# Will this change to a Trainium2 kernel pass its check?

The kernel runs 3 model parts in a row (opt350, modernb, gemma1b) on the 8 cores of one Trainium2 chip. It is written with Tile and Bass and kept as a source tree under src/, which a build step joins into one file. The check builds it, runs it in the instruction-level simulator with the race detector on, and compares the outputs with a reference. The source before the change passes.

## The change

~~~diff
--- a/src/common/consts.py
+++ b/src/common/consts.py
@@ -42,7 +42,7 @@
         self._select(whole[:], [[-1, P]], 0, 1, ALU.is_ge, MASKED)
         for b in range(2):
             for half in range(2):
-                self.nc.vector.tensor_copy(out=t[64 * half : 64 * half + 64, b], in_=whole[64 * b : 64 * b + 64])
+                self.nc.gpsimd.tensor_copy(out=t[64 * half : 64 * half + 64, b], in_=whole[64 * b : 64 * b + 64])
         return t
     def group_sum(self):
         one = self._tile("group_one", [P, 16])
@@ -50,7 +50,7 @@
             self._select(one[:], [[-1, 16]], -16 * k, 1, ALU.not_equal, 1.0)
         t = self._tile("group_sum", [P, 4, 64])
         for g in range(4):
-            self.nc.vector.tensor_copy(out=t[:, g, 16 * g : 16 * g + 16], in_=one[:])
+            self.nc.gpsimd.tensor_copy(out=t[:, g, 16 * g : 16 * g + 16], in_=one[:])
         return t
     def combine(self, name, m, weights):
         t = self._tile(name, [P, P], dtype=F32)
@@ -58,6 +58,6 @@
             self._select(t[:], [[-1, P]], m * k, 1, ALU.not_equal, 1.0)
         for j, w in enumerate(weights):
             part = t[m * j : m * (j + 1)]
-            self.nc.vector.tensor_scalar(out=part, in0=part, scalar1=w, scalar2=None, op0=ALU.mult)
+            self.nc.gpsimd.tensor_scalar(out=part, in0=part, scalar1=w, scalar2=None, op0=ALU.mult)
         return t
 
--- a/src/gemma1b/load.py
+++ b/src/gemma1b/load.py
@@ -49,11 +49,11 @@
             nc.vector.tensor_scalar(out=small[name][rows, cols], in0=ps[rows, cols], scalar1=1.0, scalar2=None, op0=ALU.add)
         yield FREE
     twice = A.work("g_twice", [P, 1], F32)
-    nc.vector.tensor_scalar(out=twice[:], in0=ctx.consts.core[:], scalar1=2.0, scalar2=None, op0=ALU.mult)
+    nc.real.gpsimd.tensor_scalar(out=twice[:], in0=ctx.consts.core[:], scalar1=2.0, scalar2=None, op0=ALU.mult)
     index = A.small.tile([P, SEQ, 4], F32, name="g_index", bufs=1)
     nc.real.gpsimd.iota(index[:], pattern=[[-1, SEQ], [-32, 4]], base=0, channel_multiplier=1, allow_small_or_imprecise_dtypes=True)
     own = small["own"] = A.small.tile([P, SEQ, 4], BF16, name="g_own", bufs=1)
-    nc.vector.tensor_scalar(out=own[:], in0=index[:], scalar1=twice[:], scalar2=None, op0=ALU.is_equal)
+    nc.real.gpsimd.tensor_scalar(out=own[:], in0=index[:], scalar1=twice[:], scalar2=None, op0=ALU.is_equal)
     yield
 def transpose_keys(ctx):
     yield ctx.stream.need("g_k")
--- a/src/modernb/tables.py
+++ b/src/modernb/tables.py
@@ -21,13 +21,13 @@
     nc.vector.tensor_copy(out=t[:, 2], in_=ps[:, 1])
     return t
 def windowed(ctx, name, gap):
-    nc = ctx.nc
+    nc = ctx.nc.real
     t = ctx.arena.small.tile(list(gap.shape), BF16, name=name, bufs=1)
-    nc.vector.tensor_tensor(out=gap[:], in0=gap[:], in1=gap[:], op=ALU.mult)
-    nc.vector.tensor_scalar(out=t[:], in0=gap[:], scalar1=float(REACH**2), scalar2=MASKED, op0=ALU.is_gt, op1=ALU.mult)
+    nc.gpsimd.tensor_tensor(out=gap[:], in0=gap[:], in1=gap[:], op=ALU.mult)
+    nc.gpsimd.tensor_scalar(out=t[:], in0=gap[:], scalar1=float(REACH**2), scalar2=MASKED, op0=ALU.is_gt, op1=ALU.mult)
     return t
 def window(ctx, s):
-    nc, A = ctx.nc, ctx.arena
+    nc, A = ctx.nc.real, ctx.arena
     gap = A("m_gap" + s.name)
     first, step = (0, 16.0) if s.block == 0 else (128, 32.0)
     iota = lambda ap, pattern, base: nc.gpsimd.iota(ap, pattern=pattern, base=base, channel_multiplier=1, allow_small_or_imprecise_dtypes=True)
@@ -35,12 +35,12 @@
     for h in range(2):
         iota(gap[:, 128 * (h + 1) : 128 * (h + 2)], [[-32, 8], [-1, 16]], first - 128 - 16 * h)
     here = A.work("m_here", [32, 1], F32)
-    nc.vector.tensor_scalar(out=here[:], in0=ctx.consts.core[:32], scalar1=step, scalar2=None, op0=ALU.mult)
-    nc.vector.tensor_scalar(out=gap[:], in0=gap[:], scalar1=here[:], scalar2=None, op0=ALU.add)
+    nc.gpsimd.tensor_scalar(out=here[:], in0=ctx.consts.core[:32], scalar1=step, scalar2=None, op0=ALU.mult)
+    nc.gpsimd.tensor_scalar(out=gap[:], in0=gap[:], scalar1=here[:], scalar2=None, op0=ALU.add)
     return windowed(ctx, f"m_window{s.name}", gap)
 def fast_window(ctx):
     gap = ctx.arena("m_gapf")
-    ctx.nc.gpsimd.iota(gap[:], pattern=[[0, 4], [-1, FAST_KEYS]], base=1, channel_multiplier=2, allow_small_or_imprecise_dtypes=True)
+    ctx.nc.real.gpsimd.iota(gap[:], pattern=[[0, 4], [-1, FAST_KEYS]], base=1, channel_multiplier=2, allow_small_or_imprecise_dtypes=True)
     return windowed(ctx, "m_windowf", gap)
 def picks(ctx):
     out = {}
~~~

## Review

The change moves table building in consts.py, load.py and tables.py from the vector engine to gpsimd, partly through nc.real. This read opens src/common/consts.py: which engine object does self.nc hold, and which tiles do the moved copies read and write?

~~~text
$ cat -n src/common/consts.py | sed -n '1,70p'
1	import numpy as np
2	from concourse import bass
3	from src.common.base import ALU, BF16, F32, MASKED, P
4	class Consts:
5	    def __init__(self, ctx):
6	        self.nc, self.arena = ctx.nc.real, ctx.arena
7	        self.ident = self._ident()
8	        self.ones = self.arena.small.tile([P, P], BF16, name="ones", bufs=1)
9	        self.nc.gpsimd.memset(self.ones[:], 1.0)
10	    def core_number(self):
11	        self.pid = self.nc.gpsimd.partition_id()
12	        table = self.nc.inline_tensor(np.arange(8, dtype=np.float32).reshape(8, 1), name="core_numbers")
13	        self.core = self.arena.small.tile([P, 1], F32, name="core", bufs=1)
14	        self.nc.gpsimd.dma_start(out=self.core[:], in_=table[bass.ds(self.pid, 1), :].to_broadcast([P, 1]))
15	    def masks(self):
16	        self.half_pick, self.half_mask = self.half_select(), self.half_causal()
17	        self.group = self.group_sum()
18	        self.row_pick = self._tile("row_pick", [6, 6, 64])
19	        self._select(self.row_pick[:], [[-1, 6], [0, 64]], 0, 1, ALU.not_equal, 1.0)
20	        self.same32 = self.combine("same32", 32, [0.25] * 4)
21	        self.same64 = self.combine("same64", 64, [0.5] * 2)
22	    def _tile(self, name, shape, value=0.0, dtype=BF16):
23	        t = self.arena.small.tile(list(shape), dtype, name=name, bufs=1)
24	        self.nc.gpsimd.memset(t[:], value)
25	        return t
26	    def _select(self, ap, pattern, base, mult, op, fill):
27	        self.nc.gpsimd.affine_select(out=ap, in_=ap, pattern=pattern, compare_op=op, fill=fill, base=base, channel_multiplier=mult)
28	    def _ident(self):
29	        t = self._tile("ident", [P, P])
30	        self._select(t[:], [[-1, P]], 0, 1, ALU.not_equal, 1.0)
31	        return t
32	    def half_select(self):
33	        t = self.arena("half_pick")
34	        self.nc.gpsimd.memset(t[:], 0.0)
35	        for b in range(2):
36	            for half in range(2):
37	                self._select(t[:, b, 64 * b : 64 * b + 64], [[-1, 64]], -64 * half, 1, ALU.not_equal, 1.0)
38	        return t
39	    def half_causal(self):
40	        whole, t = self.arena("causal"), self.arena("half_causal")
41	        self.nc.gpsimd.memset(whole[:], 0.0)
42	        self._select(whole[:], [[-1, P]], 0, 1, ALU.is_ge, MASKED)
43	        for b in range(2):
44	            for half in range(2):
45	                self.nc.vector.tensor_copy(out=t[64 * half : 64 * half + 64, b], in_=whole[64 * b : 64 * b + 64])
46	        return t
47	    def group_sum(self):
48	        one = self._tile("group_one", [P, 16])
49	        for k in range(8):
50	            self._select(one[:], [[-1, 16]], -16 * k, 1, ALU.not_equal, 1.0)
51	        t = self._tile("group_sum", [P, 4, 64])
52	        for g in range(4):
53	            self.nc.vector.tensor_copy(out=t[:, g, 16 * g : 16 * g + 16], in_=one[:])
54	        return t
55	    def combine(self, name, m, weights):
56	        t = self._tile(name, [P, P], dtype=F32)
57	        for k in range(1 - P // m, P // m):
58	            self._select(t[:], [[-1, P]], m * k, 1, ALU.not_equal, 1.0)
59	        for j, w in enumerate(weights):
60	            part = t[m * j : m * (j + 1)]
61	            self.nc.vector.tensor_scalar(out=part, in0=part, scalar1=w, scalar2=None, op0=ALU.mult)
62	        return t
~~~

In consts.py line 6 self.nc is ctx.nc.real, and the moved instructions at lines 45, 53 (copies) and 61 (a tensor_scalar) touch causal, half_causal, group_one, group_sum and the combine tiles. This read opens src/modernb/tables.py: which tiles do window, windowed and fast_window use, and who calls them?

~~~text
$ cat -n src/modernb/tables.py | sed -n '1,75p'
1	from concourse import bass
2	from src.common.base import ALU, BF16, F32, MASKED, P
3	from src.common.lanes import FREE
4	from src.modernb.config import FAST_KEYS, REACH, SETS
5	def load_rope(ctx):
6	    pool = ctx.nc.real.gpsimd
7	    for s in SETS[:2]:
8	        first, raw = 0 if s.block == 0 else 128, ctx.arena(f"m_raw{s.name}")
9	        pool.memset(raw[:], 0.0)
10	        for n, name in enumerate(("cos", "sin")):
11	            src = ctx.ins[f"modernb_{name}"][first : first + 8 * s.own, :].rearrange("(s t) c -> s t c", s=8)
12	            pool.dma_start(out=raw[: s.own, n], in_=src[bass.ds(ctx.consts.pid, 1)].rearrange("o t c -> (o t) c"))
13	def rope(ctx, s):
14	    nc, A, raw = ctx.nc, ctx.arena, ctx.arena(f"m_raw{s.name}")
15	    ps = A.bank([96, 2, 32])
16	    for j in range(3):
17	        nc.tensor.matmul(out=ps[32 * j : 32 * j + 32], lhsT=ctx.consts.ident[:32, :32], rhs=raw[:], start=True, stop=True, tile_position=(0, 32 * j))
18	    t = A.small.tile([96, 3, 32], F32, name=f"m_rope{s.name}", bufs=1)
19	    nc.vector.tensor_copy(out=t[:, 0], in_=ps[:, 0])
20	    nc.vector.tensor_scalar(out=t[:, 1], in0=ps[:, 1], scalar1=-1.0, scalar2=None, op0=ALU.mult)
21	    nc.vector.tensor_copy(out=t[:, 2], in_=ps[:, 1])
22	    return t
23	def windowed(ctx, name, gap):
24	    nc = ctx.nc
25	    t = ctx.arena.small.tile(list(gap.shape), BF16, name=name, bufs=1)
26	    nc.vector.tensor_tensor(out=gap[:], in0=gap[:], in1=gap[:], op=ALU.mult)
27	    nc.vector.tensor_scalar(out=t[:], in0=gap[:], scalar1=float(REACH**2), scalar2=MASKED, op0=ALU.is_gt, op1=ALU.mult)
28	    return t
29	def window(ctx, s):
30	    nc, A = ctx.nc, ctx.arena
31	    gap = A("m_gap" + s.name)
32	    first, step = (0, 16.0) if s.block == 0 else (128, 32.0)
33	    iota = lambda ap, pattern, base: nc.gpsimd.iota(ap, pattern=pattern, base=base, channel_multiplier=1, allow_small_or_imprecise_dtypes=True)
34	    iota(gap[:, :128], [[-1, 128]], first)
35	    for h in range(2):
36	        iota(gap[:, 128 * (h + 1) : 128 * (h + 2)], [[-32, 8], [-1, 16]], first - 128 - 16 * h)
37	    here = A.work("m_here", [32, 1], F32)
38	    nc.vector.tensor_scalar(out=here[:], in0=ctx.consts.core[:32], scalar1=step, scalar2=None, op0=ALU.mult)
39	    nc.vector.tensor_scalar(out=gap[:], in0=gap[:], scalar1=here[:], scalar2=None, op0=ALU.add)
40	    return windowed(ctx, f"m_window{s.name}", gap)
41	def fast_window(ctx):
42	    gap = ctx.arena("m_gapf")
43	    ctx.nc.gpsimd.iota(gap[:], pattern=[[0, 4], [-1, FAST_KEYS]], base=1, channel_multiplier=2, allow_small_or_imprecise_dtypes=True)
44	    return windowed(ctx, "m_windowf", gap)
45	def picks(ctx):
46	    out = {}
47	    for name, m, ranges, cols, step in (("0", 32, 3, 32, 2), ("1", 64, 2, 32, 2), ("fast", 32, 3, 8, 4)):
48	        t = ctx.consts._tile(f"m_pick{name}", [P, ranges, cols])
49	        used = min(cols, m // step)
50	        ctx.consts._select(t[:, :, :used], [[-m, ranges], [-step, used]], 1 - step, 1, ALU.not_equal, 1.0)
51	        out[name] = t
52	    return out
53	def ropes(ctx):
54	    ctx.m["rope"] = {}
55	    for s in SETS[:2]:
56	        ctx.m["rope"][s.name] = rope(ctx, s)
57	        yield FREE
58	def tables(ctx):
59	    m = ctx.m
60	    m["window"] = {}
61	    for s in SETS[:2]:
62	        m["window"][s.name] = window(ctx, s)
63	        yield FREE
64	    m["window"]["f"] = fast_window(ctx)
65	    m["pick"] = picks(ctx)
66	    m["combine"] = {"0": ctx.consts.combine("m_same0", 32, [1 / 3, 1 / 3, 1 / 3, 0.0]), "1": ctx.consts.combine("m_same1", 64, [2 / 3, 1 / 3])}
67	    yield
~~~

In consts.py line 6 self.nc is ctx.nc.real, while window, windowed and fast_window in tables.py used ctx.nc before the change; tables.py line 3 imports FREE from src/common/lanes.py. This read opens that file: which engines are wrapped, what does the plain ctx.nc object do differently, and how are instructions reordered?

~~~text
$ cat -n src/common/lanes.py | sed -n '1,80p'
1	from dataclasses import dataclass
2	from concourse import mybir
3	from src.common.base import BF16
4	FREE = "free"
5	@dataclass(frozen=True)
6	class At:
7	    time: float
8	FLIGHT = 6.5
9	HOP = 0.12
10	def columns(ap):
11	    n = 1
12	    for size in ap.shape[1:]:
13	        n *= size
14	    return n
15	def cost(engine, name, out, args, kw):
16	    n = columns(out)
17	    if engine == "tensor":
18	        n = max(64, out.shape[0] if name == "transpose" else n)
19	        tiles = 3 if kw.get("tile_position") is not None and kw["lhsT"].shape[1] <= 32 else 1
20	        return n / 1500 / tiles
21	    if engine == "vector":
22	        half = name == "tensor_copy" and out.dtype == BF16
23	        return 0.08 + n * (0.7 if half else 1.04) / 1000
24	    return 0.2 + n * (0.83 if engine == "scalar" else 1.6) / 1000
25	class Engine:
26	    SKIP = ("dma_start", "preload_act_table_set", "partition_id")
27	    def __init__(self, meter, name, engine):
28	        self.meter, self.name, self.engine = meter, name, engine
29	    def __getattr__(self, name):
30	        call = getattr(self.engine, name)
31	        if name in self.SKIP or not callable(call):
32	            return call
33	        def counted(*args, **kw):
34	            out = kw["out"] if "out" in kw else args[0]
35	            self.meter.spend(self.name, cost(self.name, name, out, args, kw))
36	            return call(*args, **kw)
37	        return counted
38	class Meter:
39	    def __init__(self, nc):
40	        self.real = nc
41	        self.busy = dict.fromkeys(("tensor", "vector", "scalar", "gpsimd"), 0.0)
42	        self.engines = {name: Engine(self, name, getattr(nc, name)) for name in self.busy}
43	        self.ready, self.last = 0.0, None
44	    def __getattr__(self, name):
45	        return self.engines[name] if name in self.engines else getattr(self.real, name)
46	    def spend(self, engine, us):
47	        if self.last not in (None, engine):
48	            self.ready = max(self.ready, self.busy[self.last] + HOP)
49	        self.busy[engine] = max(self.busy[engine], self.ready) + us
50	        self.last = engine
51	    def lighter(self):
52	        return "vector" if self.busy["vector"] <= self.busy["scalar"] + 0.1 else "scalar"
53	class Lanes:
54	    def __init__(self, ctx):
55	        self.ctx, self.ready = ctx, {"fast": 0.0, "main": 0.0}
56	    def step(self, lane, stages):
57	        meter, arena = self.ctx.nc, self.ctx.arena
58	        name, gen = stages[0]
59	        arena.now, arena.lane = arena.phase_of[name], lane
60	        meter.ready, meter.last = self.ready[lane], None
61	        try:
62	            says = next(gen)
63	        except StopIteration:
64	            stages.pop(0)
65	            return
66	        if says == FREE:
67	            return
68	        if isinstance(says, At):
69	            self.ready[lane] = max(self.ready[lane], says.time)
70	            return
71	        end = meter.ready if meter.last is None else meter.busy[meter.last]
72	        self.ready[lane] = end + (says or 0.0)
73	    def run(self, fast, main):
74	        todo = {"fast": list(fast), "main": list(main)}
75	        busy = self.ctx.nc.busy
76	        while todo["fast"] or todo["main"]:
77	            open_ = [lane for lane in ("fast", "main") if todo[lane]]
78	            now = busy["tensor"]
79	            late = [lane for lane in open_ if self.ready[lane] > now + 0.3]
80	            pick = open_[0] if len(open_) == 1 or not late else min(open_, key=lambda lane: self.ready[lane]) if len(late) == 2 else next(x for x in open_ if x not in late)
~~~

tables, masks and core_number are entered by callers that have not been seen. This grep asks where these functions and the gemma1b load steps are called, and in which order.

~~~text
$ grep -rnE 'tables\(|ropes\(|load_rope|masks\(|core_number|Consts\(|transpose_keys|Lanes?\(|Arena\(|fast_window|\bwindow\(' src
src/gemma1b/load.py:58:def transpose_keys(ctx):
src/modernb/tables.py:5:def load_rope(ctx):
src/modernb/tables.py:29:def window(ctx, s):
src/modernb/tables.py:41:def fast_window(ctx):
src/modernb/tables.py:53:def ropes(ctx):
src/modernb/tables.py:58:def tables(ctx):
src/modernb/tables.py:62:        m["window"][s.name] = window(ctx, s)
src/modernb/tables.py:64:    m["window"]["f"] = fast_window(ctx)
src/schedule.py:42:        "o_qkv0": lambda: [qkv.transpose_x(ctx, B0), turn_columns(ctx), m_tables.tables(ctx), qkv.qkv(ctx, B0)],
src/schedule.py:43:        "o_attn0": lambda: [attention.attend(ctx, B0.tiles), load.early_gains(ctx), m_tables.ropes(ctx), g_load.constants(ctx)],
src/schedule.py:62:        "g_keys": lambda: [g_load.transpose_keys(ctx)],
src/schedule.py:96:    ctx.consts = Consts(ctx)
src/schedule.py:104:    ctx.consts.masks()
src/schedule.py:105:    ctx.consts.core_number()
src/schedule.py:108:    m_tables.load_rope(ctx)
src/schedule.py:113:    arena = Arena(tc, opt_plan.BUFS + m_plan.BUFS + g_plan.BUFS, PHASE_OF)
src/schedule.py:116:    ctx.stream, lanes = Stream(ctx), Lanes(ctx)
src/common/consts.py:10:    def core_number(self):
src/common/consts.py:12:        table = self.nc.inline_tensor(np.arange(8, dtype=np.float32).reshape(8, 1), name="core_numbers")
src/common/consts.py:15:    def masks(self):
~~~

lanes.py lines 33 to 45 show that the plain ctx.nc charges a cost model and ctx.nc.real does not; lines 51 to 52 and 72 to 80 show that this steers lighter and the lane order. This read opens src/schedule.py: what runs in the stages, and in which lane and phase?

~~~text
$ cat -n src/schedule.py | sed -n '1,80p'
1	from types import SimpleNamespace
2	from src.common.arena import Arena
3	from src.common.consts import Consts
4	from src.common.lanes import FREE, Lanes, Meter, ordered
5	from src.common.stream import Stream
6	from src.common.vectors import Columns
7	from src.gemma1b import attention as g_attention
8	from src.gemma1b import ffn as g_ffn
9	from src.gemma1b import finish as g_finish
10	from src.gemma1b import load as g_load
11	from src.gemma1b import plan as g_plan
12	from src.gemma1b import qkv as g_qkv
13	from src.modernb import attention as m_attention
14	from src.modernb import ffn as m_ffn
15	from src.modernb import finish as m_finish
16	from src.modernb import keys as m_keys
17	from src.modernb import load as m_load
18	from src.modernb import plan as m_plan
19	from src.modernb import qkv as m_qkv
20	from src.modernb import tables as m_tables
21	from src.modernb.config import FAST, SET0, SET1
22	from src.opt350 import attention, ffn, finish, load, proj, qkv
23	from src.opt350 import plan as opt_plan
24	from src.opt350.config import BLOCKS
25	B0, B1 = BLOCKS
26	PHASES = [
27	    ("o_load", "", ""),
28	    ("", "", "o_qkv0 o_attn0"),
29	    ("m_load_a", "o_mix0 o_proj0 o_gather0", "o_qkv1"),
30	    ("m_load_f", "o_ffn0", "o_attn1"),
31	    ("g_load_k", "o_sum0 m_norm0 m_qkv0 m_keys0", "o_attn1b o_mix1 o_proj1 o_gather1"),
32	    ("g_load_w", "m_attnf m_projf m_ffnf g_in", "o_ffn1"),
33	    ("", "g_qkv", "g_keys o_sum1 m_norm1 m_qkv1"),
34	    ("g_load_v g_load_o g_load_u", "g_scores g_mix g_swap", "m_keys1"),
35	    ("g_load_d", "g_proj", "m_attn1"),
36	    ("", "g_up g_down g_out", "m_proj0 m_ffn0"),
37	    ("", "", "m_proj1 m_ffn1 m_out"),
38	]
39	PHASE_OF = {name: i for i, row in enumerate(PHASES) for names in row for name in names.split()}
40	def stages(ctx):
41	    return {
42	        "o_qkv0": lambda: [qkv.transpose_x(ctx, B0), turn_columns(ctx), m_tables.tables(ctx), qkv.qkv(ctx, B0)],
43	        "o_attn0": lambda: [attention.attend(ctx, B0.tiles), load.early_gains(ctx), m_tables.ropes(ctx), g_load.constants(ctx)],
44	        "o_mix0": lambda: [proj.exchange_mix(ctx, B0)],
45	        "o_qkv1": lambda: [qkv.transpose_x(ctx, B1), qkv.qkv(ctx, B1)],
46	        "o_proj0": lambda: [proj.project(ctx, B0)],
47	        "o_gather0": lambda: [proj.gather_x1(ctx, B0)],
48	        "o_ffn0": lambda: [ffn.up(ctx, B0), ffn.down(ctx, B0), ffn.scatter_parts(ctx, B0)],
49	        "o_attn1": lambda: [attention.attend(ctx, B1.tiles[:2])],
50	        "o_attn1b": lambda: [attention.attend(ctx, B1.tiles[2:])],
51	        "o_sum0": lambda: [finish.gains(ctx, B0), finish.finish(ctx, B0)],
52	        "o_mix1": lambda: [proj.exchange_mix(ctx, B1)],
53	        "m_norm0": lambda: [m_qkv.norm(ctx, SET0)],
54	        "m_qkv0": lambda: [m_qkv.qkv(ctx, SET0), m_keys.pick_fast(ctx)],
55	        "m_keys0": lambda: [m_keys.exchange0(ctx)],
56	        "o_proj1": lambda: [proj.project(ctx, B1)],
57	        "o_gather1": lambda: [proj.gather_x1(ctx, B1), finish.publish(ctx, B0)],
58	        "m_attnf": lambda: [m_attention.attend_fast(ctx)],
59	        "m_projf": lambda: [m_ffn.project(ctx, FAST)],
60	        "m_ffnf": lambda: [m_ffn.ffn(ctx, FAST)],
61	        "g_in": lambda: [g_qkv.take_input(ctx)],
62	        "g_keys": lambda: [g_load.transpose_keys(ctx)],
63	        "g_qkv": lambda: [g_qkv.qkv(ctx)],
64	        "o_ffn1": lambda: [ffn.up(ctx, B1), ffn.down(ctx, B1), ffn.scatter_parts(ctx, B1)],
65	        "g_scores": lambda: [g_attention.scores(ctx), g_attention.softmax(ctx)],
66	        "g_mix": lambda: [g_attention.mix(ctx)],
67	        "g_swap": lambda: [g_ffn.exchange_mix(ctx)],
68	        "o_sum1": lambda: [finish.gains(ctx, B1), finish.finish(ctx, B1)],
69	        "m_norm1": lambda: [finish.publish(ctx, B1), m_qkv.norm(ctx, SET1)],
70	        "m_qkv1": lambda: [m_qkv.qkv(ctx, SET1)],
71	        "m_keys1": lambda: [m_keys.exchange1(ctx)],
72	        "g_proj": lambda: [g_ffn.project(ctx)],
73	        "g_up": lambda: [g_ffn.up(ctx)],
74	        "g_down": lambda: [g_ffn.down(ctx), g_finish.gather(ctx)],
75	        "g_out": lambda: [g_finish.finish(ctx)],
76	        "m_attn1": lambda: [m_attention.attend(ctx, (SET0, SET1))],
77	        "m_proj0": lambda: [m_ffn.project(ctx, SET0)],
78	        "m_ffn0": lambda: [m_ffn.ffn(ctx, SET0)],
79	        "m_proj1": lambda: [m_ffn.project(ctx, SET1)],
80	        "m_ffn1": lambda: [m_ffn.ffn(ctx, SET1)],
~~~

The tiles of the moved instructions in tables.py and consts.py come from ctx.arena by name, from arena.small and from A.work, and schedule.py line 2 imports Arena. This read opens src/common/arena.py: how are addresses placed, and what orders a reuse of bytes?

~~~text
$ cat -n src/common/arena.py | sed -n '1,80p'
1	import random
2	from dataclasses import dataclass
3	from concourse import bass
4	from src.common.base import BF16, F32
5	SBUF_BYTES = 196 * 1024
6	ALIGN = 64
7	@dataclass(frozen=True)
8	class Buf:
9	    name: str
10	    shape: tuple
11	    dtype: object
12	    born: str
13	    dies: str
14	    over: str = ""
15	    @property
16	    def bytes(self):
17	        size = {BF16: 2, F32: 4}[self.dtype]
18	        for n in self.shape[1:]:
19	            size *= n
20	        return -(-size // ALIGN) * ALIGN
21	def pack(order, life):
22	    placed = []
23	    for b in order:
24	        lo, hi = life[b.name]
25	        offset = 0
26	        for start, end in sorted((o, o + q.bytes) for q, o in placed if life[q.name][0] <= hi and lo <= life[q.name][1]):
27	            if offset + b.bytes <= start:
28	                break
29	            offset = max(offset, end)
30	        placed.append((b, offset))
31	    return placed, max(o + b.bytes for b, o in placed)
32	def place(bufs, phase_of, limit=SBUF_BYTES, tries=800):
33	    every, bufs = bufs, [b for b in bufs if not b.over]
34	    life = {b.name: (phase_of[b.born], phase_of[b.dies]) for b in bufs}
35	    for b in every:
36	        if b.over:
37	            life[b.over] = (life[b.over][0], phase_of[b.dies])
38	    assert len(life) == len(bufs), "two buffers have one name"
39	    assert all(lo <= hi for lo, hi in life.values()), [n for n, (lo, hi) in life.items() if lo > hi]
40	    order = sorted(bufs, key=lambda b: (-b.bytes, life[b.name]))
41	    best, top = pack(order, life)
42	    used = [sum(b.bytes for b in bufs if life[b.name][0] <= i <= life[b.name][1]) for i in range(max(phase_of.values()) + 1)]
43	    rng = random.Random(1)
44	    for _ in range(tries):
45	        if top == max(used):
46	            break
47	        new = list(order)
48	        for _ in range(rng.choice((1, 1, 2, 3))):
49	            new.insert(rng.randrange(len(new)), new.pop(rng.randrange(min(len(new), 40))))
50	        placed, height = pack(new, life)
51	        if height <= top:
52	            order, best, top = new, placed, height
53	    assert top <= limit, f"the plan needs {top} bytes of a partition, {limit} are there; live in each phase: {used}"
54	    offsets = {b.name: o for b, o in best}
55	    return offsets | {b.name: offsets[b.over] for b in every if b.over}, top
56	class Arena:
57	    def __init__(self, tc, bufs, phase_of):
58	        self.tc = tc
59	        self.bufs = {b.name: b for b in bufs}
60	        self.offsets, self.top = place(bufs, phase_of)
61	        self.phase_of, self.now, self.lane = phase_of, 0, "main"
62	        self.tiles, self.consts, self.turns = {}, {}, {}
63	    def open(self, stack):
64	        tc = self.tc
65	        self.pool = stack.enter_context(tc.tile_pool(name="plan", bufs=1))
66	        self.small = stack.enter_context(tc.tile_pool(name="work", bufs=2))
67	        self.banks = stack.enter_context(tc.tile_pool(name="banks", bufs=1, space=bass.MemoryType.PSUM))
68	    def __call__(self, name):
69	        b = self.bufs[name]
70	        lo, hi = self.phase_of[b.born], self.phase_of[b.dies]
71	        assert lo <= self.now <= hi, f"{name} lives in phases {lo}..{hi} ({b.born}..{b.dies}), used in {self.now}"
72	        if name not in self.tiles:
73	            self.tiles[name] = self.pool.tile(list(b.shape), b.dtype, name=name, offset=self.offsets[name])
74	        return self.tiles[name]
75	    def slot(self, name):
76	        n = self.turns[name] = self.turns.get(name, -1) + 1
77	        t = self(name)
78	        return t[:, n % t.shape[1]]
79	    def work(self, name, shape, dtype, bufs=2):
80	        name = f"{name}_{self.lane}"
~~~

arena.py lines 68 to 74 place each arena tile at a fixed offset and assert that the current phase lies within its life. Hazards open: reused bytes of causal and m_gap, turnover of work tiles, the changed lane order from lost cost, and gpsimd support of the moved operations. lanes.py line 80 picks the lane from the ready times against the tensor cost, and schedule.py imports ordered from this file. This read asks how the run loop ends and what ordered returns.

~~~text
$ cat -n src/common/lanes.py | sed -n '73,125p'
73	    def run(self, fast, main):
74	        todo = {"fast": list(fast), "main": list(main)}
75	        busy = self.ctx.nc.busy
76	        while todo["fast"] or todo["main"]:
77	            open_ = [lane for lane in ("fast", "main") if todo[lane]]
78	            now = busy["tensor"]
79	            late = [lane for lane in open_ if self.ready[lane] > now + 0.3]
80	            pick = open_[0] if len(open_) == 1 or not late else min(open_, key=lambda lane: self.ready[lane]) if len(late) == 2 else next(x for x in open_ if x not in late)
81	            self.step(pick, todo[pick])
82	def ordered(tc):
83	    E = mybir.EngineType
84	    return tc.manual_schedule(engines={E.PE, E.Activation, E.DVE})
85	def skewed(n, *stages):
86	    for r in range(n + len(stages) - 1):
87	        for i in reversed(range(len(stages))):
88	            if 0 <= r - i < n:
89	                stages[i](r - i)
90	                yield FREE
~~~

lanes.py line 84 puts PE, Activation and DVE under manual order and leaves gpsimd out of that set. The patch moves tensor_scalar with is_gt, is_equal, mult and add, tensor_tensor with mult, and tensor_copy, partly partition-shifted, to gpsimd. This grep asks what the docs say of manual order, and of gpsimd limits, partition starts and ports shared with the vector engine.

~~~text
$ grep -rnE '[Mm]anual_schedule|manual order|done=|GpSimd.*(partition|cannot|not support|PSUM|port)|Pool.*(partition|cannot|not support|PSUM|port)' docs
(library or docs, not printed)
~~~

The grep pointed to docs/trainium-docs/engines/04-gpsimd-engine.md line 135 on when a Pool instruction holds back the next, and consts.py line 45 copies causal rows 64 and up to rows 0 and up. This read asks how the eight cores split the partitions and what that leaves unordered.

~~~text
$ cat -n docs/trainium-docs/engines/04-gpsimd-engine.md | sed -n '118,175p'
(library or docs, not printed)
~~~

04-gpsimd-engine.md says Tile adds a semaphore wait for every data edge between Pool instructions, which covers causal to half_causal in consts.py. The earlier grep also pointed to docs/trainium-docs/programming-models/02-tile.md. This grep asks where the docs state the rule for offset tiles that share bytes.

~~~text
$ grep -rnE 'offset=N|offset=|[Pp]laced tile|written order|Deadlock detected' docs/trainium-docs/programming-models/02-tile.md
(library or docs, not printed)
~~~

The docs pointed to 02-tile.md line 48: an offset tile's first write waits for the last use of earlier tiles on its bytes, which closes the reuse of causal and m_gap. The lane order may shift because uncharged work changes busy and ready, and schedule.py lines 31, 51 and 57 put finish of B0 in the fast lane and publish of B0 in main, both in phase 4. This read opens src/opt350/finish.py: what does publish read, and would a changed lane order leave it unwritten?

~~~text
$ cat -n src/opt350/finish.py | sed -n '1,45p'
1	from src.common.base import ALU, BF16
2	from src.common.exchange import broadcast
3	from src.common.tiled import accumulate_tiled, row_stats
4	from src.opt350.config import EPS
5	from src.opt350.load import row_step, spread
6	from src.opt350.proj import same
7	def finish(ctx, b):
8	    nc, A, consts, rows, i = ctx.nc, ctx.arena, ctx.consts, b.rows, b.i
9	    partR, x1, y = A(f"o_partR{i}"), A(f"o_x1{i}"), A(f"o_y{i}")
10	    ps = A.bank([128, rows.width])
11	    steps = [lambda j: (consts.ident[:, rows.part(j)], x1[:]), row_step(ctx, b, "b_down")]
12	    steps += [lambda j, g=g: (consts.group[:, g, : b.own], partR[:, g, rows.cols(j)]) for g in range(b.groups)]
13	    accumulate_tiled(nc, rows, ps, steps)
14	    yield
15	    stats = []
16	    yield from row_stats(ctx, [(slice(0, 128), ps[:])], same(ctx, b), EPS, stats)
17	    t, (mean, rstd) = A(f"o_fin{i}"), stats
18	    nc.vector.scalar_tensor_tensor(out=t[:], in0=ps[:], scalar=mean, in1=A(f"o_g_m{i}")[:], op0=ALU.subtract, op1=ALU.mult)
19	    nc.vector.scalar_tensor_tensor(out=y[:], in0=t[:], scalar=rstd, in1=A(f"o_b_m{i}")[:], op0=ALU.mult, op1=ALU.add)
20	    yield
21	def gains(ctx, b):
22	    spread(ctx, b, "g_m", "b_m")
23	    yield
24	def publish(ctx, b):
25	    nc, rows = ctx.nc, b.rows
26	    whole = nc.dram_tensor(f"y0_all{b.i}", [8 * 128, rows.width], BF16)
27	    broadcast(ctx.tc, whole[:, :], ctx.arena(f"o_y{b.i}")[:], gather="R p c -> S (R p) c")
28	    out = ctx.outs[0][b.cols, :].rearrange("(s t) (j c) -> s j t c", s=8, j=rows.ranges)
29	    src = whole[:, :].rearrange("(s j t) c -> s j t c", s=8, j=rows.ranges)
30	    for j in range(rows.ranges):
31	        nc.sync.dma_start(out=out[:, j], in_=src[:, j])
32	    yield
~~~

finish.py shows publish reads o_y. Still open is refusal by Pool. The build and the simulator decide here. This grep asks whether Python or stub lines in lib/concourse name a Pool or gpsimd refusal for these operations.

~~~text
$ grep -rnE '(GpSimd|GPSIMD|Pool|gpsimd)[^#]*(not support|unsupported|refuse|only support|cannot|can'"'"'t|must|illegal|scalar_ptr|TensorScalar)' lib/concourse
(library or docs, not printed)
~~~

The grep showed no Pool refusal of these operations, though the Rust checks are not printed. The Pool operator checks stay open and are weighed as such. Does the changed kernel build, run and match?

## Verdict

1. The change moves mask, window and own building from DVE to gpsimd; the window and own work leaves the Meter's cost model through nc.real (lanes.py 33-37), while the work of consts.py was on nc.real before.
2. Reused bytes: causal and the m_gap tiles sit at fixed arena offsets. 02-tile.md says Tile makes the first write of an overlapping tile wait for the last use. That closes the reuse of causal and m_gap.
3. Pool cores: consts.py 45 copies across partitions 64 apart right after affine_select. 04-gpsimd-engine.md says Tile waits for every data edge, so this pair is ordered.
4. Engine order: lanes.py 84 fixes PE, Activation and DVE; Pool is free and its new readers and writers are ordinary Tile accesses. The g_twice and m_here tiles have two buffers for one and two uses.
5. Lane order: less cost can shift lighter and lane picks. Work tiles are named by lane. publish of B0 in main needs o_y0 from the fast lane in phase 4; o_mix1 and gather_x1 stand before it in main. That o_y0 is written by then is likely, not proved.
6. Open: Pool refusal of tensor_scalar with a tile scalar or a comparison (no limit found). The refusal weighs most; it likely does not fire.

Forecast: passes.

## The check

~~~text
tile_stack_opt350_modernb_gemma1b.py: 38 modules, 1728 lines
Relative error of output 0 in the simulator: 4.240e-03
Relative error of output 1 in the simulator: 6.571e-03
Relative error of output 2 in the simulator: 9.390e-03
1 passed
~~~

## What the pass rests on

The changed kernel passed. consts.py line 45 copies causal across partitions right after the affine_select of line 42, now both on gpsimd, so Tile's wait between two Pool instructions bears the result. This grep asks what the race detector's stub says of such pairs.

~~~text
$ grep -rnE 'Pool|Q7|GpSimd|gpsimd|same engine|program order|partition' lib/concourse/race_detector.pyi
(library or docs, not printed)
~~~

A section with done= holds raw Bass, in which 02-tile.md says Tile adds no wait even within one engine. This grep asks how the docs describe a race between consecutive Pool instructions in the simulator.

~~~text
$ grep -rnE 'race detector|RaceCondition' docs/trainium-docs
(library or docs, not printed)
~~~

The stub's grep named no Pool rule, while 04-gpsimd-engine.md line 145 says the detector reports an unwaited Pool pair; 02-vector-engine.md concerns DVE. This patch puts the selection and four copies of half_causal into a done= section with a counted semaphore. Does removing just the internal wait make the check fail?

The safety of half_causal rests on the wait that Tile adds between the gpsimd affine_select that writes causal and the gpsimd copies that read causal, two of which move its rows to the other half of the partitions. By 04-gpsimd-engine.md, with no wait between two Pool instructions, a core may start the second while other cores still write the output of the first, unless an instruction's own implementation keeps them apart. Inside a done= section Tile adds no wait between instructions, while the semaphore value of 5 still orders later readers of the listed tiles behind. The race detector should then report the affine_select write of causal against a copy that reads it as a data race.

~~~diff
--- a/src/common/consts.py
+++ b/src/common/consts.py
@@ -39,10 +39,12 @@
     def half_causal(self):
         whole, t = self.arena("causal"), self.arena("half_causal")
         self.nc.gpsimd.memset(whole[:], 0.0)
-        self._select(whole[:], [[-1, P]], 0, 1, ALU.is_ge, MASKED)
-        for b in range(2):
-            for half in range(2):
-                self.nc.gpsimd.tensor_copy(out=t[64 * half : 64 * half + 64, b], in_=whole[64 * b : 64 * b + 64])
+        made = self.arena.tc.alloc_semaphore("half_causal_made")
+        with self.arena.tc.tile_critical(name="half_causal_body", done={(made, 5): [whole[:], t[:]]}):
+            self.nc.gpsimd.affine_select(out=whole[:], in_=whole[:], pattern=[[-1, P]], compare_op=ALU.is_ge, fill=MASKED, base=0, channel_multiplier=1).then_inc(made, 1)
+            for b in range(2):
+                for half in range(2):
+                    self.nc.gpsimd.tensor_copy(out=t[64 * half : 64 * half + 64, b], in_=whole[64 * b : 64 * b + 64]).then_inc(made, 1)
         return t
     def group_sum(self):
         one = self._tile("group_one", [P, 16])
~~~

The build should succeed and the race detector should stop the run with a RaceCondition on causal between the gpsimd affine_select and a gpsimd tensor_copy. No deadlock and no wrong values are expected first.

~~~text
tile_stack_opt350_modernb_gemma1b.py: 38 modules, 1730 lines
E   concourse.bass_interp.WorkerRaceCondition: Worker process crashed during simulation: 1 (exit code 1), 2 (exit code 1), 3 (exit code 1), 5 (exit code 1), 6 (exit code 1), 7 (exit code 1), 8 (exit code 1)
E   Worker 1 raised bass_rust.RaceCondition: Single-core race (core 0)
E   READ(causal_227) without proper synchronization with prior op WRITE(causal_227) which is Pool instruction #13, but this READ is only synchronized with Pool instructions through #10.
E   Prior Instruction I-232 :  PL TensorScalarAffineSelect wait:S[Pool_88]>=5 out=[dt.bfloat16@causal_227_set:[[128, 128], [1, 128]]] in=[R[Pool_val_-243269632_233], dt.bfloat16@causal_227_set:[[128, 128], [1, 128]]] base=0 pattern=[[-1, 128]] channel_multiplier=1 compare_op=AluOpType.is_ge fill_value=nan  update:S[half_causal_made]++1 layer=timed_kernel
E   Current Instruction I-235 :  PL TensorCopy out=[dt.bfloat16@half_causal_228_set:[[256, 64], [1, 128]]] in=[dt.bfloat16@causal_227_set:[[128, 64], [1, 128]]]  update:S[half_causal_made]++1 layer=timed_kernel
E   Prior WRITE AP: PhysicalAccessPattern(ap=[[128, 128], [1, 128]], offset=0, dtype=dt.bfloat16, dynamic_ap_info=None, memref='causal_227', memsetref='causal_227_set', shape_register=None, bass_ap=None)
E   Current READ AP: PhysicalAccessPattern(ap=[[128, 64], [1, 128]], offset=0, dtype=dt.bfloat16, dynamic_ap_info=None, memref='causal_227', memsetref='causal_227_set', shape_register=None, bass_ap=None)
E   Shadow view of prior WRITE:28
E   Shadow view of current READ:36
E   Prior Instruction Traceback:
E     File "test_sim_stack_opt350_modernb_gemma1b.py", line 1161, in test_tile_stack_opt350_modernb_gemma1b
E       _rtest()
E     File "test_sim_stack_opt350_modernb_gemma1b.py", line 867, in test_tile_stack_opt350_modernb_gemma1b
E       _ret = tile_stack_opt350_modernb_gemma1b_kernel(tc, ins, outs)
E     File "src/main.py:9, in tile_stack_opt350_modernb_gemma1b_kernel
E       schedule__run(tc, ins, outs, stack)
E     File "src/schedule.py:122, in schedule__run
E       fetch[name]()
E     File "src/schedule.py:85, in <lambda>
E       "o_load": lambda: schedule__first_loads(ctx),
E     File "src/schedule.py:104, in schedule__first_loads
E       ctx.consts.masks()
E     File "src/common/consts.py:16, in masks
E       self.half_pick, self.half_mask = self.half_select(), self.half_causal()
E     File "src/common/consts.py:44, in half_causal
E       self.nc.gpsimd.affine_select(out=whole[:], in_=whole[:], pattern=[[-1, common_base__P]], compare_op=common_base__ALU.is_ge, fill=common_base__MASKED, base=0, channel_multiplier=1).then_inc(made, 1)
E   Current Instruction Traceback:
E     File "test_sim_stack_opt350_modernb_gemma1b.py", line 1161, in test_tile_stack_opt350_modernb_gemma1b
E       _rtest()
E     File "test_sim_stack_opt350_modernb_gemma1b.py", line 867, in test_tile_stack_opt350_modernb_gemma1b
E       _ret = tile_stack_opt350_modernb_gemma1b_kernel(tc, ins, outs)
E     File "src/main.py:9, in tile_stack_opt350_modernb_gemma1b_kernel
E       schedule__run(tc, ins, outs, stack)
E     File "src/schedule.py:122, in schedule__run
E       fetch[name]()
E     File "src/schedule.py:85, in <lambda>
E       "o_load": lambda: schedule__first_loads(ctx),
E     File "src/schedule.py:104, in schedule__first_loads
E       ctx.consts.masks()
E     File "src/common/consts.py:16, in masks
...
E     File "src/common/consts.py:47, in half_causal
E       self.nc.gpsimd.tensor_copy(out=t[64 * half : 64 * half + 64, b], in_=whole[64 * b : 64 * b + 64]).then_inc(made, 1)
E   caused by RuntimeError: in instruction I-235: OpDebugInfo(OpDebugInfoData { op_name: None, tensorizer_id: None, filename: Some("tile_stack_opt350_modernb_gemma1b.py"), lineno: Some(153), bass_funcname: Some("common_consts__Consts.half_causal"), kernel_name: Some("test_tile_stack_opt350_modernb_gemma1b:timed_kernel"), 
E   (The other workers' errors are in this exception's `raised`, and on stderr.)
1 failed
~~~

## Why

The change moves the copies from causal into half_causal (src/common/consts.py) to gpsimd, the engine of the affine_select that writes causal. As ordinary Tile code, for which 04-gpsimd-engine.md has Tile add a semaphore wait at each data edge, it passed. The try put selection and copies into a tile_critical section with done= on half_causal_made and wrote no wait between them. Worker 1 raised RaceCondition: a TensorCopy's read of causal was synchronized with Pool instructions only through #10, while the affine_select's write was #13. The runs do not isolate the copies that cross partitions, the other moved work or the altered cost accounting. In these runs, half_causal held with its copies as ordinary Tile code and failed with selection and copies in a done= section without a wait between them.

Read before the verdict: src/common/consts.py:1-70, src/modernb/tables.py:1-75, src/common/lanes.py:1-80, src/schedule.py:1-80, src/common/arena.py:1-80, src/common/lanes.py:73-125, docs/trainium-docs/engines/04-gpsimd-engine.md:118-175, src/opt350/finish.py:1-45.
